# Will this change to a Trainium2 kernel pass its check?

The kernel runs 4 model parts in a row (eva02, gmlpl, whispd, pythia410) on the 8 cores of one Trainium2 chip. It is written with Tile and Bass and kept as a source tree under src/, which a build step joins into one file. The check builds it, runs it in the instruction-level simulator with the race detector on, and compares the outputs with a reference. The source before the change passes.

## The change

~~~diff
--- a/src/eva02/front.py
+++ b/src/eva02/front.py
@@ -27,6 +27,7 @@
 class Tables:
     def __init__(self, env, s, p, k):
         self.env, self.s, self.p, self.k = env, s, p, k
+        self.rows_turned = p.cols.turn_pe(env, k.ident, s)
     def expand(self):
         nc, p, s = self.env.nc, self.p, self.s
         self.expanded = []
@@ -37,22 +38,21 @@
                 t = s.pool(nc.gpsimd.tensor_copy(dst, src))
             self.expanded.append(t)
         s.keep(t, p.cs)
-    def turn(self):
+    def turn(self, ready):
         nc, p, s = self.env.nc, self.p, self.s
-        ps, free = self.env.arena.bank16(6, c.TOKENS), None
         for i in range(2):
-            wait(nc.tensor, self.expanded[i], free)
+            ps = self.env.arena.bank16(6 + i, c.TOKENS)
+            wait(nc.tensor, self.expanded[i], ready[6 + i])
             for j in range(c.SLOTS):
                 tr = nc.tensor.transpose(ps[:, j * 128:(j + 1) * 128], p.csx[:, i, j, :], self.k.ident[:])
             u = s.pe(tr)
-            wait(nc.scalar, u)
+            wait(nc.vector, u)
             table = (p.cos, p.sin)[i]
-            free = s.act(nc.scalar.copy(table[:, :c.TOKENS].rearrange("p (t s) -> p s t", s=c.SLOTS), ps.rearrange("p (s t) -> p s t", s=c.SLOTS)))
-            wait(nc.gpsimd, free)
+            t = s.dve(nc.vector.tensor_copy(table[:, :c.TOKENS].rearrange("p (t s) -> p s t", s=c.SLOTS), ps.rearrange("p (s t) -> p s t", s=c.SLOTS)))
+            wait(nc.gpsimd, t)
             self.done = s.pool(nc.gpsimd.tensor_copy(table[:, c.TOKENS:], table[:, :128]))
+        self.copied = t
         s.keep(u, p.csx)
-        wait(nc.tensor, free)
-        self.rows_turned = p.cols.turn_pe(self.env, self.k.ident, s)
     def columns(self):
         nc, p, s = self.env.nc, self.p, self.s
         s.keep(s.dve(nc.vector.tensor_copy(p.ga[:], p.ga16[:])), p.ga16)
--- a/src/eva02/steps.py
+++ b/src/eva02/steps.py
@@ -8,11 +8,13 @@
     pairs, a = env.arena.pairs, env.arena
     w, wb = p.w["a"], p.w["b"]
     with Section(env, "eva_front") as s:
+        warm(env, s, k, 10)
         tabs = front.Tables(env, s, p, k)
-        warm(env, s, k, 10)
-        normed = front.norm(env, s, p, {0: tabs.expand, 1: tabs.turn, 4: tabs.columns})
+        normed = front.norm(env, s, p, {4: tabs.columns})
+        tabs.expand()
         ready = front.turn(env, s, p, k, normed, tabs)
         raw, qraw = front.keys_queries(env, s, p, w, ready)
+        tabs.turn(ready)
         kr = front.Rotation(env, s, p, p.raw[:], p.kk[:], slice(0, c.TOKENS), a.pair(2, front.HALF), p.turnsin[0][:])
         qa = front.Rotation(env, s, p, w.raw[:], w.q[:], slice(0, 256), a.bank(3, 256), p.turnsin[1][:, :256])
         qb = front.Rotation(env, s, p, wb.raw[:], wb.q[:], slice(256, 640), a.bank(1, 384), p.turnsin[0][:, :384])
@@ -25,7 +27,7 @@
         kr.sine()
         qa.add()
         kr.add()
-        vdone = front.values(env, s, p, None, ready)
+        vdone = front.values(env, s, p, tabs.copied, ready)
         qb.swap(qbraw)
         qb.cosine(qbraw, tabs.done)
         qb.sine(kr.done)
~~~

## Review

The diff moves the table transposes after keys_queries and onto two banks, moves their copies out of PSUM from the scalar to the vector engine, and moves turn_pe to the constructor. This read of src/eva02/front.py from the Tables class named in the diff asks what expand, turn, norm, front.turn and their callbacks do with banks and waits.

~~~text
$ cat -n src/eva02/front.py | sed -n '1,80p'
1	from concourse.mybir import AluOpType as Alu
2	from concourse.mybir import ActivationFunctionType as Act
3	from src.common.norm import row_apply, row_stats
4	from src.common.section import wait
5	from src.common.warm import warm
6	from src.eva02 import config as c
7	ON_ACT = (1, 3, 5)
8	HALF = c.TOKENS // 2
9	def norm(env, s, p, beside):
10	    nc, out = env.nc, []
11	    for i in range(c.SLOTS):
12	        buf = p.ln1[i]
13	        t = row_stats(env, s, buf, p.x[i][:], c.EPS)
14	        if i < c.SLOTS - 1:
15	            wait(nc.vector, buf.aggregated)
16	            u = s.dve(nc.vector.tensor_scalar(out=buf.mv[:, 0:1], in0=buf.mv[:, 0:1], scalar1=-1.0, scalar2=None, op0=Alu.mult))
17	            wait(nc.gpsimd, t, u)
18	            t = s.pool(nc.gpsimd.tensor_tensor(out=buf.mv[:, 0:1], in0=buf.mv[:, 0:1], in1=buf.mv[:, 1:2], op=Alu.mult))
19	            wait(nc.scalar, t)
20	            out.append(s.act(nc.scalar.activation(out=p.xn[i][:], in_=p.x[i][:], func=Act.Identity, scale=buf.mv[:, 1:2], bias=buf.mv[:, 0:1])))
21	            s.keep(out[-1], buf.mv)
22	        else:
23	            out.append(row_apply(env, s, buf, p.xn[i][:], p.x[i][:], t))
24	        if i in beside:
25	            beside[i]()
26	    return out
27	class Tables:
28	    def __init__(self, env, s, p, k):
29	        self.env, self.s, self.p, self.k = env, s, p, k
30	    def expand(self):
31	        nc, p, s = self.env.nc, self.p, self.s
32	        self.expanded = []
33	        for i in range(2):
34	            for two in range(2):
35	                dst = p.csx[:, i].rearrange("p s (h e two) -> p s h e two", h=c.HEADS, two=2)[:, :, :, :, two]
36	                src = p.cs[:, i].unsqueeze(2).to_broadcast([128, c.SLOTS, c.HEADS, 32])
37	                t = s.pool(nc.gpsimd.tensor_copy(dst, src))
38	            self.expanded.append(t)
39	        s.keep(t, p.cs)
40	    def turn(self):
41	        nc, p, s = self.env.nc, self.p, self.s
42	        ps, free = self.env.arena.bank16(6, c.TOKENS), None
43	        for i in range(2):
44	            wait(nc.tensor, self.expanded[i], free)
45	            for j in range(c.SLOTS):
46	                tr = nc.tensor.transpose(ps[:, j * 128:(j + 1) * 128], p.csx[:, i, j, :], self.k.ident[:])
47	            u = s.pe(tr)
48	            wait(nc.scalar, u)
49	            table = (p.cos, p.sin)[i]
50	            free = s.act(nc.scalar.copy(table[:, :c.TOKENS].rearrange("p (t s) -> p s t", s=c.SLOTS), ps.rearrange("p (s t) -> p s t", s=c.SLOTS)))
51	            wait(nc.gpsimd, free)
52	            self.done = s.pool(nc.gpsimd.tensor_copy(table[:, c.TOKENS:], table[:, :128]))
53	        s.keep(u, p.csx)
54	        wait(nc.tensor, free)
55	        self.rows_turned = p.cols.turn_pe(self.env, self.k.ident, s)
56	    def columns(self):
57	        nc, p, s = self.env.nc, self.p, self.s
58	        s.keep(s.dve(nc.vector.tensor_copy(p.ga[:], p.ga16[:])), p.ga16)
59	        ct = p.cols.turn_dve(self.env, s, self.rows_turned)
60	        wait(nc.vector, ct)
61	        self.bq8 = s.dve(nc.vector.tensor_scalar(out=p.bq8[:], in0=p.cols("b_q"), scalar1=0.125, scalar2=None, op0=Alu.mult))
62	        pairs = p.rot[:].rearrange("p (e two) -> p e two", two=2)
63	        ident = self.k.ident[:].rearrange("p (e two) -> p e two", two=2)
64	        nc.vector.tensor_scalar_mul(pairs[:, :, 0], ident[:, :, 1], -1.0)
65	        self.free = s.dve(nc.vector.tensor_copy(pairs[:, :, 1], ident[:, :, 0]))
66	def turn(env, s, p, k, normed, tables):
67	    nc, a = env.nc, env.arena
68	    turned = [None] * c.KT
69	    def block(kt, i):
70	        tr = nc.tensor.transpose(a.bank16(kt, c.TOKENS)[:, i * 128:(i + 1) * 128], p.xn[i][:, kt::c.KT], k.ident[:])
71	        if i == c.SLOTS - 1:
72	            turned[kt] = s.pe(tr)
73	    for i in range(c.SLOTS):
74	        wait(nc.tensor, normed[i])
75	        for kt in range(6):
76	            block(kt, i)
77	        if i < c.SLOTS - 1:
78	            warm(env, s, k, 3)
79	    wait(nc.tensor, tables.free)
80	    for kt in (6, 7):
~~~

Those lines show the old turn used bank16(6) with a scalar copy and a PE wait before turn_pe, and front.turn fills bank16(kt), kt 6 and 7 coming after tables.free. This read continues where that listing ends, inside front.turn, and asks what ready, keys_queries, Rotation and values hold, use and wait for.

~~~text
$ cat -n src/eva02/front.py | sed -n '80,159p'
80	    for kt in (6, 7):
81	        for i in range(c.SLOTS):
82	            block(kt, i)
83	    ready = []
84	    for kt in range(c.KT):
85	        ps, g, b = a.bank16(kt, c.TOKENS), p.ga[:, 0, kt:kt + 1], p.ga[:, 1, kt:kt + 1]
86	        if kt in ON_ACT:
87	            wait(nc.scalar, turned[kt], tables.free)
88	            ready.append(s.act(nc.scalar.activation(out=p.ht[:, kt, :], in_=ps, func=Act.Identity, scale=g, bias=b)))
89	        else:
90	            wait(nc.vector, turned[kt])
91	            ready.append(s.dve(nc.vector.tensor_scalar(out=p.ht[:, kt, :], in0=ps, scalar1=g, scalar2=b, op0=Alu.mult, op1=Alu.add)))
92	    s.keep(turned[-1], *p.x, *p.xn)
93	    s.keep(ready, p.ga)
94	    return ready
95	def keys_queries(env, s, p, w, ready):
96	    nc, a = env.nc, env.arena
97	    ps, pq = a.pair(0, HALF), a.bank(2, w.n * 128)
98	    t0 = w.slots[0] * 128
99	    for kt in range(c.KT):
100	        wait(nc.tensor, ready[:3], ready[kt])
101	        for h in range(2):
102	            mm = nc.tensor.matmul(ps[:, h, :], lhsT=p.wk[:, kt, :], rhs=p.ht[:, kt, h * HALF:(h + 1) * HALF], start=kt == 0, stop=kt == c.KT - 1)
103	        if kt == c.KT - 1:
104	            t = s.pe(mm)
105	        mm = nc.tensor.matmul(pq, lhsT=p.wq[:, kt, :], rhs=p.ht[:, kt, t0:t0 + w.n * 128], start=kt == 0, stop=kt == c.KT - 1)
106	    wait(nc.scalar, t)
107	    raw = s.act(nc.scalar.activation(out=p.raw[:].rearrange("p (h n) -> p h n", h=2), in_=ps, func=Act.Identity, bias=p.cols("b_k")))
108	    wait(nc.vector, s.pe(mm))
109	    qraw = s.dve(nc.vector.tensor_scalar(out=w.raw[:], in0=pq, scalar1=p.cols("b_q"), scalar2=0.125, op0=Alu.add, op1=Alu.mult))
110	    return raw, qraw
111	class Rotation:
112	    def __init__(self, env, s, p, src, dst, cols, ps, tmp):
113	        self.env, self.s, self.p, self.src, self.dst, self.cols, self.ps, self.tmp = env, s, p, src, dst, cols, ps, tmp
114	        self.two, self.table = len(ps.shape) == 3, slice(cols.start + 128, cols.stop + 128)
115	    def view(self, t):
116	        return t.rearrange("p (h n) -> p h n", h=2) if self.two else t
117	    def swap(self, raw, free=None):
118	        nc = self.env.nc
119	        wait(nc.tensor, raw, free)
120	        if self.two:
121	            for h in range(2):
122	                mm = nc.tensor.matmul(self.ps[:, h, :], lhsT=self.p.rot[:], rhs=self.src[:, h * HALF:(h + 1) * HALF], start=True, stop=True)
123	        else:
124	            mm = nc.tensor.matmul(self.ps, lhsT=self.p.rot[:], rhs=self.src, start=True, stop=True)
125	        self.swapped = self.s.pe(mm)
126	    def cosine(self, raw, tables, on_pool=False):
127	        nc = self.env.nc
128	        engine, mark = (nc.gpsimd, self.s.pool) if on_pool else (nc.vector, self.s.dve)
129	        wait(engine, raw, tables)
130	        self.first = mark(engine.tensor_tensor(out=self.dst, in0=self.src, in1=self.p.cos[:, self.table], op=Alu.mult))
131	    def sine(self, before=None):
132	        nc = self.env.nc
133	        wait(nc.vector, self.swapped, before)
134	        self.read = self.s.dve(nc.vector.tensor_tensor(out=self.view(self.tmp), in0=self.ps, in1=self.view(self.p.sin[:, self.table]), op=Alu.mult))
135	    def add(self):
136	        wait(self.env.nc.vector, self.first, self.read)
137	        self.done = self.s.dve(self.env.nc.vector.tensor_tensor(out=self.dst, in0=self.dst, in1=self.tmp, op=Alu.add))
138	        return self.done
139	def queries(env, s, p, w, bank, free, ready):
140	    nc = env.nc
141	    t0, n = w.slots[0] * 128, w.n * 128
142	    ps = env.arena.bank(bank, n)
143	    wait(nc.tensor, free, ready)
144	    for kt in range(c.KT):
145	        mm = nc.tensor.matmul(ps, lhsT=p.wq[:, kt, :], rhs=p.ht[:, kt, t0:t0 + n], start=kt == 0, stop=kt == c.KT - 1)
146	    wait(nc.scalar, s.pe(mm))
147	    return s.act(nc.scalar.activation(out=w.raw[:], in_=ps, func=Act.Identity, scale=0.125, bias=p.bq8[:]))
148	def values(env, s, p, free, ready):
149	    nc, a = env.nc, env.arena
150	    wait(nc.tensor, free, ready)
151	    for i in range(c.SLOTS):
152	        ps = a.bank(6 + i // 4, 512)[:, (i % 4) * 128:(i % 4 + 1) * 128]
153	        for kt in range(c.KT):
154	            mm = nc.tensor.matmul(ps, lhsT=p.ht[:, kt, i * 128:(i + 1) * 128], rhs=p.wv[:, kt, :], start=kt == 0, stop=kt == c.KT - 1)
155	        if i == 3:
156	            t = s.pe(mm)
157	    wait(nc.scalar, t)
158	    a1 = s.act(nc.scalar.copy(p.v[:, 0:4, :].rearrange("p i e -> p (i e)"), a.bank(6)))
159	    wait(nc.scalar, s.pe(mm))
~~~

Those lines show cosine waiting on a passed tables mark, sine on swapped and before, and values writing banks 6 and 7 after free and ready. The second diff file is src/eva02/steps.py; this read asks which marks cosine and sine of kr, qa and qb receive, and what else runs in eva_front.

~~~text
$ cat -n src/eva02/steps.py | sed -n '1,62p'
1	from src.common import shared_stats
2	from src.common.rows import turn_slots
3	from src.common.section import Section, wait
4	from src.common.warm import warm
5	from src.eva02 import config as c
6	from src.eva02 import ffn, front, own
7	def project(env, k, p):
8	    pairs, a = env.arena.pairs, env.arena
9	    w, wb = p.w["a"], p.w["b"]
10	    with Section(env, "eva_front") as s:
11	        tabs = front.Tables(env, s, p, k)
12	        warm(env, s, k, 10)
13	        normed = front.norm(env, s, p, {0: tabs.expand, 1: tabs.turn, 4: tabs.columns})
14	        ready = front.turn(env, s, p, k, normed, tabs)
15	        raw, qraw = front.keys_queries(env, s, p, w, ready)
16	        kr = front.Rotation(env, s, p, p.raw[:], p.kk[:], slice(0, c.TOKENS), a.pair(2, front.HALF), p.turnsin[0][:])
17	        qa = front.Rotation(env, s, p, w.raw[:], w.q[:], slice(0, 256), a.bank(3, 256), p.turnsin[1][:, :256])
18	        qb = front.Rotation(env, s, p, wb.raw[:], wb.q[:], slice(256, 640), a.bank(1, 384), p.turnsin[0][:, :384])
19	        qa.swap(qraw, ready)
20	        kr.swap(raw, ready)
21	        qbraw = front.queries(env, s, p, wb, 0, raw, None)
22	        kr.cosine(raw, None, on_pool=True)
23	        qa.cosine(qraw, tabs.done)
24	        qa.sine()
25	        kr.sine()
26	        qa.add()
27	        kr.add()
28	        vdone = front.values(env, s, p, None, ready)
29	        qb.swap(qbraw)
30	        qb.cosine(qbraw, tabs.done)
31	        qb.sine(kr.done)
32	        qb.add()
33	        s.keep(kr.done, p.raw, p.kk)
34	        s.keep(qa.done, w.raw, w.q)
35	        s.keep(qb.done, wb.raw, wb.q)
36	        s.keep(s.now("pe"), p.ht, p.wk, p.wq, p.wv, p.rot, k.ident)
37	        s.keep(vdone, p.v, pairs[3], pairs[4])
38	        s.keep([qb.read, qbraw], pairs[0])
39	        s.keep([qa.read, qraw], pairs[1])
40	        s.keep(kr.read, pairs[2])
41	        s.keep(qb.done, *p.turnsin, p.cos, p.sin, p.cols.cols)
42	        s.keep(vdone, p.cols.cols, p.bq8)
43	def columns(env, k, *sets):
44	    with Section(env, "columns") as s:
45	        free = None
46	        for cols in sets:
47	            wait(env.nc.tensor, free)
48	            free = cols.turn(env, k.ident, s)
49	            s.keep(free, cols.cols, env.arena.pairs[3])
50	def attend(env, pipe, rounds=None):
51	    with Section(env, "eva_attend") as s:
52	        pipe.use(s)
53	        pipe.run(rounds) if rounds else pipe.finish()
54	def own_rows(env, k, p, wave, pair, idle=0):
55	    with Section(env, f"eva_own_{wave}") as s:
56	        env.fill.idle(s, idle)
57	        own.after_attention(env, s, p, k, p.w[wave], pair if isinstance(pair, int) else pair.take()[0])
58	def gate(env, k, p, wave, slots=None, idle=0):
59	    w, pairs = p.w[wave], env.arena.pairs
60	    slots = range(w.n) if slots is None else slots
61	    with Section(env, f"eva_gate_{wave}") as s:
62	        env.fill.idle(s, idle)
~~~

As tables mark, tabs.done goes to qa.cosine and qb.cosine and None to kr.cosine; kr.sine is passed no mark, and in the diff tabs.copied goes to values. Since the life of csx now reaches past the writing of ht and raw, this grep for the names in the diff and the tiles beside them asks where csx, cs, cos, sin, turnsin and turn_pe are placed.

~~~text
$ grep -rnE 'csx|\bcs\b|turnsin|turn_pe|turn_dve|p\.cos\b|p\.sin\b|"cos"|"sin"|def bank16|def warm|"xn|"ht|rows_turned' src
src/common/warm.py:3:def warm(env, s, k, n):
src/common/arena.py:42:    def bank16(self, i, n=1024, rows=128):
src/common/columns.py:21:    def turn_pe(self, env, ident, s):
src/common/columns.py:25:    def turn_dve(self, env, s, turned):
src/common/columns.py:31:        return self.turn_dve(env, s, self.turn_pe(env, ident, s))
src/pythia410/plan.py:25:        self.cs = t("p_cs", [c.B, 2, c.ROT])
src/pythia410/cache.py:25:    nc.gpsimd.tensor_scalar(out=p.tab[:, :, 0:2, :], in0=p.cs[:].unsqueeze(2).to_broadcast(both), scalar1=0.125, scalar2=None, op0=Alu.mult)
src/pythia410/cache.py:26:    nc.gpsimd.tensor_copy(p.tab[:, :, 2:4, :], p.cs[:].unsqueeze(2).to_broadcast(both))
src/pythia410/load.py:13:    small = p.cols.loads() + [(p.cs, p.cs[:, i, :], env.ins["pythia410_" + n][0].partition_broadcast(c.B)) for i, n in enumerate(("cos", "sin"))]
src/eva02/front.py:35:                dst = p.csx[:, i].rearrange("p s (h e two) -> p s h e two", h=c.HEADS, two=2)[:, :, :, :, two]
src/eva02/front.py:36:                src = p.cs[:, i].unsqueeze(2).to_broadcast([128, c.SLOTS, c.HEADS, 32])
src/eva02/front.py:39:        s.keep(t, p.cs)
src/eva02/front.py:46:                tr = nc.tensor.transpose(ps[:, j * 128:(j + 1) * 128], p.csx[:, i, j, :], self.k.ident[:])
src/eva02/front.py:49:            table = (p.cos, p.sin)[i]
src/eva02/front.py:53:        s.keep(u, p.csx)
src/eva02/front.py:55:        self.rows_turned = p.cols.turn_pe(self.env, self.k.ident, s)
src/eva02/front.py:59:        ct = p.cols.turn_dve(self.env, s, self.rows_turned)
src/eva02/front.py:130:        self.first = mark(engine.tensor_tensor(out=self.dst, in0=self.src, in1=self.p.cos[:, self.table], op=Alu.mult))
src/eva02/front.py:134:        self.read = self.s.dve(nc.vector.tensor_tensor(out=self.view(self.tmp), in0=self.ps, in1=self.view(self.p.sin[:, self.table]), op=Alu.mult))
src/eva02/plan.py:13:        self.cs = t("e_cs", [128, 2, c.SLOTS, 32])
src/eva02/plan.py:14:        self.csx = t("e_csx", [128, 2, c.SLOTS, 128])
src/eva02/plan.py:19:        self.turnsin = [t("e_turnsin0", [128, c.TOKENS])]
src/eva02/plan.py:34:        self.turnsin.append(t("e_turnsin1", [128, 384]))
src/eva02/steps.py:16:        kr = front.Rotation(env, s, p, p.raw[:], p.kk[:], slice(0, c.TOKENS), a.pair(2, front.HALF), p.turnsin[0][:])
src/eva02/steps.py:17:        qa = front.Rotation(env, s, p, w.raw[:], w.q[:], slice(0, 256), a.bank(3, 256), p.turnsin[1][:, :256])
src/eva02/steps.py:18:        qb = front.Rotation(env, s, p, wb.raw[:], wb.q[:], slice(256, 640), a.bank(1, 384), p.turnsin[0][:, :384])
src/eva02/steps.py:41:        s.keep(qb.done, *p.turnsin, p.cos, p.sin, p.cols.cols)
src/eva02/load.py:8:    tables = [(p.cs, p.cs[:, i], s("eva02_" + n).rearrange("(p s) e -> p s e", p=128)) for i, n in enumerate(("cos", "sin"))]
~~~

The tiles are made in src/eva02/plan.py, csx at line 14, turnsin at 19 and 34; the grep did not show where cos and sin are made. This read of the plan asks for the allocator, the order of tiles and which explicit sharing csx, turnsin, ht or raw have.

~~~text
$ cat -n src/eva02/plan.py | sed -n '1,60p'
1	from src.common.arena import BF16, F32
2	from src.common.columns import Columns
3	from src.common.norm import NormBuffers, STATS
4	from src.eva02 import config as c
5	class Plan:
6	    def __init__(self, env, k):
7	        a, s = env.arena, env.src
8	        t = a["front"].take
9	        self.x = [t(f"e_x{i}", [128, c.D]) for i in range(c.SLOTS)]
10	        self.xn = [t(f"e_xn{i}", [128, c.D]) for i in range(c.SLOTS)]
11	        self.ht = t("e_ht", [128, c.KT, c.TOKENS])
12	        self.wk, self.wq, self.wv = (t(f"e_w{n}", [128, c.KT, c.COLS]) for n in "kqv")
13	        self.cs = t("e_cs", [128, 2, c.SLOTS, 32])
14	        self.csx = t("e_csx", [128, 2, c.SLOTS, 128])
15	        self.ga16 = t("e_ga16", [128, 2, c.KT])
16	        self.ga = t("e_ga", [128, 2, c.KT], F32)
17	        self.raw = t("e_rawk", [128, c.TOKENS])
18	        self.ln1 = [NormBuffers(a["front"], f"e_ln1_{i}", 128, c.D, k.power) for i in range(c.SLOTS)]
19	        self.turnsin = [t("e_turnsin0", [128, c.TOKENS])]
20	        a["front"].rewind()
21	        self.wgu = t("e_wgu", [128, c.KT, 2, c.FF])
22	        self.wdown = t("e_wdown", [c.FFW, c.FFK, c.D])
23	        t = a["main"].take
24	        self.brow = [None, t("e_brow1", [1, c.D])]
25	        self.bgu = t("e_bgu", [1, 2, c.FF])
26	        self.silu = [t(f"e_silu{i}", [128, c.FF]) for i in range(2)]
27	        vec = [(n, s("eva02_" + n), 128) for n in ("g_m", "b_m")] + [(n, s("eva02_" + n), c.FFW) for n in ("g_hid", "b_hid")]
28	        self.cols2 = Columns(env, a["main"], "e2", 6, vec)
29	        env.main_free = a["main"].at
30	        self.brow[0] = t("e_brow0", [1, c.D])
31	        self.cos = t("e_cos", [128, c.TOKENS + 128])
32	        self.sin = t("e_sin", [128, c.TOKENS + 128])
33	        self.rot = t("e_rot", [128, 128])
34	        self.turnsin.append(t("e_turnsin1", [128, 384]))
35	        self.bq8 = t("e_bq8", [128, 1], F32)
36	        self.kk = t("e_kk", [128, c.TOKENS])
37	        self.v = t("e_v", [128, c.SLOTS, c.COLS])
38	        self.neg = [t(f"e_neg{i}", [128, 1], F32) for i in range(2)]
39	        self.sum = [t(f"e_sum{i}", [128, 1], F32) for i in range(2)]
40	        self.p = [t(f"e_p{i}", [128, c.TOKENS]) for i in range(2)]
41	        self.pt = [t(f"e_pt{i}", [128, c.TOKENS]) for i in range(2)]
42	        self.wo = t("e_wo", [128, c.D])
43	        self.w = {w: Wave(env, a["wave_" + w], k, w) for w in c.WAVES}
44	        self.cols = Columns(env, a["main"], "e", 6, [(n, s("eva02_" + n), 128) for n in ("b_q", "b_k", "b_v")])
45	class Wave:
46	    def __init__(self, env, zone, k, w):
47	        t, n, own = zone.take, len(c.WAVES[w]), c.own_rows(w)
48	        self.name, self.slots, self.own, self.n = w, c.WAVES[w], own, n
49	        self.land = t(f"e_land_{w}", [128, n, c.D])
50	        self.rows = t(f"e_rows_{w}", [128, n, c.D])
51	        self.ht = t(f"e_ht2_{w}", [128, c.KT, n * 128])
52	        self.part = t(f"e_part_{w}", [128, n, c.D])
53	        self.raw = t(f"e_raw_{w}", [128, n * 128])
54	        self.q = t(f"e_q_{w}", [128, n * 128])
55	        self.mixt = t(f"e_mixt_{w}", [128, n * 128])
56	        self.xo = t(f"e_xo_{w}", [own, c.D])
57	        self.x1 = t(f"e_x1_{w}", [own, c.D], F32)
58	        self.xn = t(f"e_xn2_{w}", [own, c.D])
59	        self.ln = NormBuffers(zone, f"e_ln2_{w}", own, c.D, k.power)
60	        self.hid = t(f"e_hid_{w}", [128, n, c.FF])
~~~

The grep placed turn_pe at line 21 and turn_dve at line 25 of src/common/columns.py. This read asks which bank turn_pe writes, what it waits for before reading its rows, and whether anything orders the later writers of that bank behind the vector reads of turn_dve.

~~~text
$ cat -n src/common/columns.py | sed -n '1,45p'
1	from src.common.arena import BF16, F32
2	from src.common.section import wait
3	class Columns:
4	    def __init__(self, env, zone, prefix, bank, vectors):
5	        self.first, n, self.widths = {}, 0, {}
6	        for name, ap, width in vectors:
7	            self.first[name], self.widths[name] = n, width
8	            n += ap.shape[0] // width
9	        assert n <= 128
10	        self.rows = zone.take(f"{prefix}_rows", [n, 128], BF16)
11	        self.cols = zone.take(f"{prefix}_cols", [128, n], F32)
12	        self.n, self.bank, self.vectors = n, bank, vectors
13	    def clear(self, env):
14	        env.nc.vector.memset(self.rows[:], 0.0)
15	    def loads(self):
16	        out = []
17	        for name, ap, width in self.vectors:
18	            k, at = ap.shape[0] // width, self.first[name]
19	            out.append((self.rows, self.rows[at:at + k, :width], ap.rearrange("(k w) -> k w", w=width)))
20	        return out
21	    def turn_pe(self, env, ident, s):
22	        t = s.pe(env.nc.tensor.transpose(env.arena.bank16(self.bank, self.n), self.rows[:], ident[:self.n, :self.n]))
23	        s.keep(t, ident, self.rows)
24	        return t
25	    def turn_dve(self, env, s, turned):
26	        wait(env.nc.vector, turned)
27	        t = s.dve(env.nc.vector.tensor_copy(self.cols[:], env.arena.bank16(self.bank, self.n)))
28	        s.keep(t, self.cols)
29	        return t
30	    def turn(self, env, ident, s):
31	        return self.turn_dve(env, s, self.turn_pe(env, ident, s))
32	    def block(self, name, n):
33	        return self.cols[:, self.first[name]:self.first[name] + n]
34	    def __call__(self, name, j=0, rows=None):
35	        at = self.first[name] + j
36	        return self.cols[:rows or self.widths[name], at:at + 1]
~~~

The grep placed bank16 at line 42 of src/common/arena.py. This read asks whether bank16(6) and bank16(7) are separate banks, which pairs they belong to, and how a pair, bank and bank16 of one index overlap in PSUM.

~~~text
$ cat -n src/common/arena.py | sed -n '1,60p'
1	from concourse import mybir
2	BF16, F32, U8 = mybir.dt.bfloat16, mybir.dt.float32, mybir.dt.uint8
3	WIDTH = {BF16: 2, F32: 4, U8: 1}
4	BASE = 16512
5	TOP = 229312
6	HOME = (0, 0, 1, 1, 2, 2, 3, 4)
7	class Zone:
8	    def __init__(self, nc, name, start, end):
9	        self.nc, self.name, self.start, self.end, self.at, self.high = nc, name, start, end, start, start
10	    def take(self, name, shape, dtype=BF16):
11	        size = WIDTH[dtype]
12	        for n in shape[1:]:
13	            size *= n
14	        size = (size + 31) // 32 * 32
15	        assert self.at + size <= self.end, f"zone {self.name}: {name} needs {size} bytes, {self.end - self.at} left"
16	        tensor = self.nc.alloc_sbuf_tensor_at(name, list(shape), dtype, offset=self.at)
17	        self.at += size
18	        self.high = max(self.high, self.at)
19	        return tensor
20	    def rewind(self, to=None):
21	        self.at = self.start if to is None else to
22	class Arena:
23	    def __init__(self, nc, zones):
24	        self.nc = nc
25	        assert nc.sbuf_base <= BASE
26	        self.slab = nc.alloc_sbuf_tensor("arena", [128, TOP - nc.sbuf_base], U8)
27	        at, self.zones = BASE, {}
28	        for name, size in zones:
29	            self.zones[name] = Zone(nc, name, at, at + size)
30	            at += size
31	        assert at <= TOP, f"zones reach {at - TOP} bytes past the end"
32	        self.pairs = [nc.alloc_psum_tensor(f"banks{i}", [128, 1 + (i < 3), 512], F32) for i in range(5)]
33	    def __getitem__(self, name):
34	        return self.zones[name]
35	    def span(self, name, first, last):
36	        self.zones[name] = Zone(self.nc, name, self.zones[first].start, self.zones[last].end)
37	        return self.zones[name]
38	    def homes(self, banks):
39	        return [self.pairs[i] for i in sorted({HOME[b] for b in banks})]
40	    def bank(self, i, n=512, rows=128):
41	        return self.pairs[HOME[i]][:rows, i % 2 if i < 6 else 0, :n]
42	    def bank16(self, i, n=1024, rows=128):
43	        return self.pairs[HOME[i]][:].bitcast(BF16)[:rows, i % 2 if i < 6 else 0, :n]
44	    def pair(self, i, n=512, rows=128):
45	        return self.pairs[i][:rows, :, :n]
~~~

Arena puts bank 6 in pairs[3] and bank 7 in pairs[4]; plan shows e_csx in zone front, whose start is reused by e_wgu and e_wdown; turn_pe writes bank 6 without a wait of its own. Open hazards: the pool copy of cos before kr.cosine with None, csx against its successor, turn_pe's bank. This read of the imported src/common/section.py asks what wait, marks and keep enforce.

~~~text
$ cat -n src/common/section.py | sed -n '1,70p'
1	from collections import namedtuple
2	Tick = namedtuple("Tick", "line n")
3	class Line:
4	    def __init__(self, tc, name, step=1):
5	        self.sem, self.step, self.n = tc.alloc_semaphore(name), step, 0
6	    def mark(self, inst):
7	        inst.then_inc(self.sem, self.step)
8	        self.n += self.step
9	        return Tick(self, self.n)
10	    @property
11	    def now(self):
12	        return Tick(self, self.n)
13	def flat(ticks):
14	    for t in ticks:
15	        if isinstance(t, (list, tuple)) and not isinstance(t, Tick):
16	            yield from flat(t)
17	        elif t is not None:
18	            yield t
19	def wait(engine, *ticks):
20	    top = {}
21	    for t in flat(ticks):
22	        if t.n > top.get(t.line, 0):
23	            top[t.line] = t.n
24	    for line, n in top.items():
25	        engine.wait_ge(line.sem, n)
26	class Section:
27	    def __init__(self, env, name):
28	        self.env, self.name, self.done = env, name, {}
29	        self.lines, self.kept, self.bank7 = env.lines, {}, None
30	    def __enter__(self):
31	        for line in self.lines.values():
32	            line.n = 0
33	        self.guard = self.env.tc.tile_critical(name=self.name, done=self.done)
34	        self.guard.__enter__()
35	        return self
36	    def __exit__(self, *error):
37	        if error[0] is None:
38	            for (_, line), (tensor, n) in self.kept.items():
39	                self.done.setdefault((line.sem, n), []).append(tensor[:])
40	            for line in self.lines.values():
41	                if line.n:
42	                    self.done.setdefault((line.sem, line.n), [])
43	        return self.guard.__exit__(*error)
44	    def pe(self, inst):
45	        return self.lines["pe"].mark(inst)
46	    def act(self, inst):
47	        return self.lines["act"].mark(inst)
48	    def dve(self, inst):
49	        return self.lines["dve"].mark(inst)
50	    def pool(self, inst):
51	        return self.lines["pool"].mark(inst)
52	    def now(self, name):
53	        return self.lines[name].now
54	    def keep(self, ticks, *tensors):
55	        for tick in flat([ticks]):
56	            for tensor in tensors:
57	                key = tensor.name, tick.line
58	                if tick.n > self.kept.get(key, (None, 0))[1]:
59	                    self.kept[key] = tensor, tick.n
~~~

Section is named in line 3 of src/eva02/steps.py, and columns at front.py lines 59 to 60 waits on the vector engine's own mark. This grep asks where the docs state whether two instructions of one engine are ordered by the queue alone for the race detector.

~~~text
$ grep -rnE '[Ss]ame[- ]engine|race.?detect|program order|pipelin.*(RAW|hazard)|in-order' docs
(library or docs, not printed)
~~~

Section shows wait emits semaphore waits on listed marks and keep releases at the highest mark. The docs grep pointed to 04-gpsimd-engine.md line 145, where an unwaited Pool pair is reported. This read asks when a Pool read after a Pool write needs a wait, which decides the copy into cos at front.py line 52 against cosine at 130.

~~~text
$ cat -n docs/trainium-docs/engines/04-gpsimd-engine.md | sed -n '118,150p'
(library or docs, not printed)
~~~

For back-to-back Pool instructions in raw Bass, those lines ask for a wait where one reads partitions that another Q7 core wrote in the one just before it; they leave open the same partitions, as in the tail copy of cos read by kr.cosine. raw precedes tabs.turn, so it does not cover that copy. From line 145's mention of the race detector, this grep asks how lib treats same-engine Pool pairs.

~~~text
$ grep -rnE '([Rr]ace|RAW|read.after.write|same.engine|relaxed).*(Pool|POOL|GpSimd|gpsimd|[Ss]ame.[Ee]ngine|same.partition|Q7)|(Pool|GpSimd|gpsimd|Q7|[Ss]ame.[Ee]ngine).*([Rr]ace (det|cond)|unwaited|RAW|read.after.write|relaxed order)' lib/concourse
(library or docs, not printed)
~~~

Those lib lines do not state how the detector treats same-engine Pool pairs. From warm and row_stats, imported at front.py lines 3 and 5, this grep over src/common asks which bank warm writes, against turn_pe's bank 6 and tabs.turn's bank 7, and whether Pool reads of Pool results carry a wait there.

~~~text
$ grep -rnE 'gpsimd|s\.pool|bank7|warm|nc\.tensor\.matmul|aggregated|\.bank\(' src/common
src/common/norm.py:19:    wait(nc.gpsimd, ready)
src/common/norm.py:20:    wait(nc.gpsimd, s.pool(nc.gpsimd.tensor_scalar(out=x, in0=x, scalar1=eps, scalar2=None, op0=Alu.add)))
src/common/norm.py:21:    return s.pool(nc.gpsimd.tensor_tensor(out=x, in0=x, in1=power, op=Alu.pow))
src/common/norm.py:33:    t = buf.aggregated = s.dve(nc.vector.bn_aggr(out=buf.mv[:], in_=buf.st[:]))
src/common/warm.py:3:def warm(env, s, k, n):
src/common/warm.py:7:    wait(env.nc.tensor, s.bank7)
src/common/warm.py:8:    s.bank7 = None
src/common/warm.py:10:        mm = env.nc.tensor.matmul(env.arena.bank(BANK), lhsT=k.ident[:], rhs=from_ident, start=True, stop=True)
src/common/warm.py:24:        warm(self.env, s, self.k, n)
src/common/warm.py:28:        wait(self.env.nc.tensor, s.bank7)
src/common/warm.py:29:        s.bank7 = work(s)
src/common/warm.py:30:        s.keep(s.bank7, *self.env.arena.homes([BANK]))
src/common/section.py:29:        self.lines, self.kept, self.bank7 = env.lines, {}, None
src/common/constants.py:12:        nc.gpsimd.memset(self.ident32[:], 1.0)
src/common/constants.py:13:        nc.gpsimd.affine_select(out=self.ident32[:], in_=self.ident32[:], pattern=[[-1, 128]], compare_op=Alu.is_equal, fill=0.0, base=0, channel_multiplier=1)
src/common/constants.py:30:        me = env.rank_on(nc.gpsimd)
src/common/constants.py:32:            nc.gpsimd.tensor_copy(tile[:], self.ident[:8 * a, bass.ds(me * a, a)])
src/common/constants.py:33:        nc.gpsimd.tensor_copy(self.half[:], self.ident[:96, bass.ds(me // 4 * 48, 48)])
src/common/rows.py:4:from src.common.warm import warm
src/common/rows.py:14:        warm(env, s, k, 1)
src/common/own.py:16:            nc.tensor.matmul(ps[:, h, :], lhsT=k.ones[:, :rows], rhs=bias[:, cols], start=True, stop=False)
src/common/own.py:19:            nc.tensor.matmul(ps[:, h, :], lhsT=lhs, rhs=rhs[:, cols], start=first, stop=False)
src/common/own.py:22:            mm = nc.tensor.matmul(ps[:, h, :], lhsT=pick(k, n, b, a), rhs=land[:, b, cols], start=first and b == 0, stop=b == n - 1)
src/common/shared_stats.py:6:    ps = env.arena.bank(bank, 128, n)
src/common/shared_stats.py:17:    ps = env.arena.bank(bank, 8 * cols).rearrange("p (r s) -> p r s", r=8)
~~~

norm.py line 20 puts a Pool wait on Pool's own mark before line 21 reads that result on the same partitions, which suggests the need; the grep left the bank named BANK in warm without its number. Does the check report the unwaited cos copy that kr.cosine reads on Pool?

## Verdict

1. The change moves expand and tabs.turn behind norm and keys_queries, uses bank16(6) and bank16(7), copies on the vector engine, and moves turn_pe to the constructor.
2. Banks: the transposes wait for ready[6] and ready[7], the vector reads at front.py 91; values gets tabs.copied, the last vector copy. Those edges are closed. block(6) waits for tables.free, marked after turn_dve's read. The number of BANK in warm.py 10 was not read, so turn_pe's bank against warm stays open; likely harmless.
3. csx: keep(u, p.csx) follows the later transposes, and section.py 38-39 releases at that mark. Which later tiles of zone front take csx's bytes was not read; open, likely harmless.
4. The heaviest risk: front.py 52 writes cos[:, TOKENS:] on Pool. kr.cosine (steps.py 22, front.py 130) reads cos[:, 128:TOKENS+128] on Pool and waits for raw alone. Before, tabs.turn ran inside norm, and the later Pool marks at line 18 led through normed, the PE transposes and ready to raw. Now raw comes from matmuls traced before tabs.turn and covers neither copy. The vector copy is covered by wait(nc.gpsimd, t); the Pool tail is not. tabs.done goes to qa.cosine and qb.cosine, on the vector engine.
5. The Pool page says, for back-to-back Pool instructions in raw Bass, that queue order is no barrier between Q7 cores, and that the simulator's detector reports the pair without a wait where one reads partitions that another Q7 core wrote in the one just before it; norm.py 20 waits even on the same partitions. The detector's rule for that case was not read, yet a race is likely.

Forecast: data race.

## The check

~~~text
tile_stack_eva02_gmlpl_whispd_pythia410.py: 48 modules, 2346 lines
E   concourse.bass_interp.WorkerRaceCondition: Worker process crashed during simulation: 1 (exit code 1), 2 (exit code 1), 3 (exit code 1), 4 (exit code 1), 5 (exit code 1), 6 (exit code 1), 7 (exit code 1), 8 (exit code 1)
E   Worker 1 raised bass_rust.RaceCondition: Single-core race (core 0)
E   READ(timed_kernel/e_cos_154) without proper synchronization with prior op WRITE(timed_kernel/e_cos_154) which is Pool instruction #29, but this READ is only synchronized with Pool instructions through #28.
E   Prior Instruction I-661 :  PL TensorCopy wait:S[line_dve]>=31 out=[dt.bfloat16@timed_kernel/e_cos_154_set+640:[[768, 128], [1, 128]]] in=[dt.bfloat16@timed_kernel/e_cos_154_set:[[768, 128], [1, 128]]]  update:S[line_pool]++1 layer=timed_kernel
E   Current Instruction I-692 :  PL TensorTensor wait:S[line_act]>=8 out=[dt.bfloat16@timed_kernel/e_kk_159_set:[[640, 128], [1, 640]]] in=[dt.bfloat16@timed_kernel/e_rawk_133_set:[[640, 128], [1, 640]], dt.bfloat16@timed_kernel/e_cos_154_set+128:[[768, 128], [1, 640]]] op=AluOpType.mult  update:S[line_pool]++1 layer=timed_kernel
E   Prior WRITE AP: PhysicalAccessPattern(ap=[[768, 128], [1, 128]], offset=640, dtype=dt.bfloat16, dynamic_ap_info=None, memref='timed_kernel/e_cos_154', memsetref='timed_kernel/e_cos_154_set', shape_register=None, bass_ap=None)
E   Current READ AP: PhysicalAccessPattern(ap=[[768, 128], [1, 640]], offset=128, dtype=dt.bfloat16, dynamic_ap_info=None, memref='timed_kernel/e_cos_154', memsetref='timed_kernel/e_cos_154_set', shape_register=None, bass_ap=None)
E   Shadow view of prior WRITE:293
E   Shadow view of current READ:320
E   Prior Instruction Traceback:
E     File "test_sim_stack_eva02_gmlpl_whispd_pythia410.py", line 1161, in test_tile_stack_eva02_gmlpl_whispd_pythia410
E       _rtest()
E     File "test_sim_stack_eva02_gmlpl_whispd_pythia410.py", line 867, in test_tile_stack_eva02_gmlpl_whispd_pythia410
E       _ret = tile_stack_eva02_gmlpl_whispd_pythia410_kernel(tc, ins, outs)
E     File "src/main.py:9, in tile_stack_eva02_gmlpl_whispd_pythia410_kernel
E       schedule__run(tc, ins, outs)
E     File "src/schedule.py:164, in schedule__run
E       schedule__program(env, k, stream, e, g, w, q)
E     File "src/schedule.py:40, in schedule__program
E       eva02_steps__project(env, k, e)
E     File "src/eva02/steps.py:17, in eva02_steps__project
E       tabs.turn(ready)
E     File "src/eva02/front.py:53, in turn
E       self.done = s.pool(nc.gpsimd.tensor_copy(table[:, eva02_config__TOKENS:], table[:, :128]))
E   Current Instruction Traceback:
E     File "test_sim_stack_eva02_gmlpl_whispd_pythia410.py", line 1161, in test_tile_stack_eva02_gmlpl_whispd_pythia410
E       _rtest()
E     File "test_sim_stack_eva02_gmlpl_whispd_pythia410.py", line 867, in test_tile_stack_eva02_gmlpl_whispd_pythia410
E       _ret = tile_stack_eva02_gmlpl_whispd_pythia410_kernel(tc, ins, outs)
E     File "src/main.py:9, in tile_stack_eva02_gmlpl_whispd_pythia410_kernel
E       schedule__run(tc, ins, outs)
E     File "src/schedule.py:164, in schedule__run
E       schedule__program(env, k, stream, e, g, w, q)
E     File "src/schedule.py:40, in schedule__program
E       eva02_steps__project(env, k, e)
E     File "src/eva02/steps.py:24, in eva02_steps__project
E       kr.cosine(raw, None, on_pool=True)
E     File "src/eva02/front.py:130, in cosine
E       self.first = mark(engine.tensor_tensor(out=self.dst, in0=self.src, in1=self.p.cos[:, self.table], op=eva02_front__Alu.mult))
E   caused by RuntimeError: in instruction I-692: OpDebugInfo(OpDebugInfoData { op_name: None, tensorizer_id: None, filename: Some("tile_stack_eva02_gmlpl_whispd_pythia410.py"), lineno: Some(1125), bass_funcname: Some("eva02_front__Rotation.cosine"), kernel_name: Some("test_tile_stack_eva02_gmlpl_whispd_pythia410:timed_kernel"), 
E   (The other workers' errors are in this exception's `raised`, and on stderr.)
1 failed
~~~

## Finding the cause

The check did report the cos pair: Pool #29, the tail copy at front.py line 53, and the read at line 130 from steps.py line 24, synchronized with Pool only through #28. Does passing tabs.done to kr.cosine order that read, with the moved transposes kept, and does any other unordered pair then appear?

The message names a read of e_cos by I-692, the kr.cosine at steps.py line 24 and front.py line 130, unordered after I-661, the tail copy at front.py line 53. Both run on Pool. The copy writes 128 columns from 640; the read takes 640 columns from 128, up to column 767, so columns 640 to 767 are in both. I-692 waits for line_act >= 8 alone, the raw mark, which comes from keys_queries and precedes tabs.turn. It is synchronized with Pool only through #28, and the copy is #29. Before the change tabs.turn ran inside norm, and later Pool marks at norm's line 18 led through the activations and the transposes to raw. Moving tabs.turn(ready) below keys_queries set it off, while kr.cosine still passed None for tables.

~~~diff
--- a/src/eva02/steps.py
+++ b/src/eva02/steps.py
@@ -21,7 +21,7 @@
         qa.swap(qraw, ready)
         kr.swap(raw, ready)
         qbraw = front.queries(env, s, p, wb, 0, raw, None)
-        kr.cosine(raw, None, on_pool=True)
+        kr.cosine(raw, tabs.done, on_pool=True)
         qa.cosine(qraw, tabs.done)
         qa.sine()
         kr.sine()
~~~

The check likely passes. Pool then waits for its own tabs.done mark, which follows both tail copies, before kr.cosine reads cos. The wait cannot block, since the copies stand ahead of it on Pool and need only the vector copies. A race on csx's memory or on turn_pe's bank, whose lines were not all read, would be the likeliest remaining failure.

~~~text
tile_stack_eva02_gmlpl_whispd_pythia410.py: 48 modules, 2346 lines
Relative error of output 0 in the simulator: 5.331e-03
Relative error of output 1 in the simulator: 6.437e-03
Relative error of output 2 in the simulator: 7.844e-03
Relative error of output 3 in the simulator: 8.276e-03
1 passed
~~~

## Why

In src/eva02/front.py, tabs.turn writes the last 128 columns of p.cos on Pool, and kr.cosine reads them, also on Pool. Before the change, tabs.turn ran inside norm; later Pool marks there led through the activations, normed, the transposes and ready to raw, so raw covered the copy. The change moves tabs.turn below keys_queries, so raw's mark comes from work issued before the copy, and kr.cosine still gets None for tables. The check raised RaceCondition on e_cos: the write is Pool instruction #29, the read synchronized with Pool only through #28. Passing tabs.done to kr.cosine, the one edit, made the check pass. In these versions, the Pool read of cos passed where its wait, on raw or tabs.done, covered the Pool copy, and failed where only Pool's queue order stood between them.

Read before the verdict: src/eva02/front.py:1-80, src/eva02/front.py:80-159, src/eva02/steps.py:1-62, src/eva02/plan.py:1-60, src/common/columns.py:1-45, src/common/arena.py:1-60, src/common/section.py:1-70, docs/trainium-docs/engines/04-gpsimd-engine.md:118-150.
